# Will this change to a Trainium2 kernel pass its check?

The kernel runs 3 model parts in a row (qformer, siglip, santa) on the 8 cores of one Trainium2 chip. It is written with Tile and Bass and kept as a source tree under src/, which a build step joins into one file. The check builds it, runs it in the instruction-level simulator with the race detector on, and compares the outputs with a reference. The source before the change passes.

## The change

~~~diff
--- a/src/common/consts.py
+++ b/src/common/consts.py
@@ -1,17 +1,20 @@
+from concourse import mybir
 import ml_dtypes
 import numpy as np
 from src.common.arena import BF, F32
 class Consts:
     def __init__(self, k, put):
-        self.id32, self.ident = put("id32", [128, 128], F32), put("ident", [128, 128], BF)
-        self.ones = put("ones", [128, 128], BF)
+        self.ones, self.ident = put("ones", [128, 128], BF), put("ident", [128, 128], BF)
         self.epses = put("epses", [128, 2], F32)
-    def tables(self, nc):
+    def identity(self, k, s, ones):
+        s.pool.wait(ones)
+        how = dict(pattern=[[1, 128]], base=0, channel_multiplier=-1, compare_op=mybir.AluOpType.is_equal, fill=0.0)
+        s.pool.did(k.nc.gpsimd.affine_select(out=self.ident[:], in_=self.ones[:], **how))
+    def masks(self, nc):
         rows = np.zeros((8, 128), np.float32)
         rows[0::2, :64] = 1.0
         rows[1::2, 64:] = 1.0
-        half = nc.inline_tensor(rows.astype(ml_dtypes.bfloat16), name="half")
-        return nc.inline_tensor(np.eye(128, dtype=np.float32), name="eye"), half
+        return nc.inline_tensor(rows.astype(ml_dtypes.bfloat16), name="half")
     def fill(self, k, s):
         nc, pool = k.nc, s.pool
         for view, value in ((self.epses[:, 0:1], 1e-5), (self.epses[:, 1:2], 1e-6)):
--- a/src/common/setup.py
+++ b/src/common/setup.py
@@ -3,21 +3,15 @@
 from src.qformer import load as qformer_load
 def setup(k, p):
     nc, c, act, sp, take = k.nc, k.consts, k.nc.scalar, k.nc.sync, k.stream.take
-    eye, half = c.tables(nc)
+    half = c.masks(nc)
     with Section(k, "tokens") as s:
-        sem = take()
-        act.dma_start(out=c.id32[:], in_=eye[:, :]).then_inc(sem, 16)
-        s.counted(sem, 16, c.id32)
-        a = s.dve.did(nc.vector.memset(c.ones[:], 1.0))
-        b = s.dve.did(nc.vector.memset(k.warm.source[:], 1.0))
-        s.hand(c.ones, a)
-        s.hand(k.warm.source, b)
-        nc.vector.wait_ge(sem, 16)
-        s.dve.did(nc.vector.tensor_copy(c.ident[:], c.id32[:]))
-        for t, queue, (view, source) in zip(p.x_nat, (act, act, sp), qformer_load.tokens(k, p)):
+        for t, (view, source) in zip(p.x_nat, qformer_load.tokens(k, p)):
             sem = take()
-            queue.dma_start(out=view, in_=source).then_inc(sem, 16)
+            act.dma_start(out=view, in_=source).then_inc(sem, 16)
             s.counted(sem, 16, t)
+        ones = s.dve.did(nc.vector.memset(c.ones[:], 1.0))
+        s.dve.did(nc.vector.memset(k.warm.source[:], 1.0))
+        c.identity(k, s, ones)
     k.act_pid = act.partition_id()
     for t, view, source in qformer_load.value_weights(k, p):
         k.stream.load(t, (view, source), queue=act)
--- a/src/qformer/load.py
+++ b/src/qformer/load.py
@@ -33,7 +33,7 @@
     return [(p.w_v, p.w_v[:], blocks(k, "w_v")[:, :, own]), (p.row_v, p.row_v[:], k.ins["qformer_b_v"][own].unsqueeze(0))]
 def first(k, p, st):
     x = k.ins["qformer_x"]
-    src = k.ins["qformer_mem"].rearrange("(t p) f -> p t f", p=128)
+    src = k.ins["qformer_mem"].rearrange("(p t) f -> p t f", t=4)
     for t, cols in zip(p.mem_nat, (slice(0, 768), slice(768, 1408))):
         st.load(t, (t[:], src[:, :, cols]))
     st.load(p.x_own, (p.x_own[0:12, :], x[bass.ds(k.pid * 12, 12), :]), (p.x_own[12:32, :], x[bass.ds(k.pid * 20 + 96, 20), :]))
--- a/src/qformer/self_attention.py
+++ b/src/qformer/self_attention.py
@@ -31,10 +31,11 @@
     return keys, units, values, made
 def run(k, s, p, work, beside):
     keys, units, values, made = work
+    values(0)
     units = [(p.qz[:, u, :], p.kT_self[:], [keys, *units[u]]) for u in range(3)]
     groups = heads.whole(lambda t: p.v_self[:, t, :])
     nothing = lambda s: None
-    fill = [nothing, lambda s: values(0), lambda s: values(1), nothing, beside]
+    fill = [nothing, lambda s: values(1), nothing, nothing, beside]
     a = attend(k, s, units, 2, (groups, made), SCALE, SELF, k.attn.views(3, 2), heads.finish(k, s, p), fill)
     s.hand(p.mix_give, a)
 
--- a/src/schedule.py
+++ b/src/schedule.py
@@ -66,30 +66,30 @@
         k.x = Exchanges(k, names, [*p.shared(), *s.shared(), *t.shared(), k.y0_all, k.y1_all])
         setup(k, p)
         qformer_load.first(k, p, st)
+        qformer_load.later_vectors(k, k.stack3)
+        more_vectors(k, "vectors3", k.nc.sync, k.stack3)
+        extra = [*siglip_load.vectors(k, k.stack4), *santa_load.vectors(k, t, k.stack4)]
+        more_vectors(k, "vectors4", k.nc.sync, k.stack4, extra)
         qformer.self_half(k, p)
         st.after(p.mix_got[0])
         qformer_load.cross(k, p, st)
-        qformer_load.later_vectors(k, k.stack3)
-        more_vectors(k, "vectors3", k.nc.sync, k.stack3)
         qformer.first_out(k, p)
         qformer.cross_queries(k, p)
         st.after(p.x[0].all[-1])
         qformer_load.late(k, p, st)
         qformer_load.ffn_weights(k, p, st)
+        santa_load.loads(k, t, st, ("w_k",))
+        siglip_load.out_rest(k, st)
         qformer.cross_half(k, p)
-        extra = [*siglip_load.vectors(k, k.stack4), *santa_load.vectors(k, t, k.stack4)]
-        more_vectors(k, "vectors4", k.nc.sync, k.stack4, extra)
-        siglip_load.out_rest(k, st)
-        santa_load.loads(k, t, st, ("w_k",))
         qformer.second_out(k, p)
         st.after(p.x[1].all[-1])
         siglip_load.loads(k, s, st)
-        siglip_load.up_rest(k, s, st)
         qformer.ffn(k, p)
         pack(k, s)
         st.after(p.y.got[1])
         siglip_load.out_weights(k, s, st, slice(0, 4))
         siglip_load.down_rest(k, s, st)
+        siglip_load.up_rest(k, s, st)
         between(k, p, s)
         st.after(s.x[0].all[1])
         siglip_load.out_weights(k, s, st, slice(4, 8))
@@ -98,12 +98,12 @@
         natural(k, "y0_rows", p.y0T, p.y0, 6, (3,))
         st.after(s.mix_got)
         siglip_load.down_weights(k, s, st)
-        santa_load.loads(k, t, st, ("w_v",))
         siglip.out(k, s)
         st.after(s.x[1].all[1])
         santa_load.cache(k, "k_past", t.k_nat, st)
         for i in range(2):
             santa_load.half(k, st, "w_q", t.w_q, i)
+        santa_load.loads(k, t, st, ("w_v",))
         send(k, "y0", k.y0_all, p.y0, behind=s.x[1].all[1])
         siglip.ffn(k, s)
         santa.turn_keys(k, t)
~~~

## Review

The diff removes id32, builds ident on the Pool engine with affine_select, and no longer hands ones or warm.source out of the "tokens" section in src/common/setup.py. This look asks which lines in src read or write ident, ones, id32 and warm.source, and where hand, did and counted are defined.

~~~text
$ grep -rnE 'id32|ident\b|\.ones\b|warm\b|def (hand|did|counted|wait|after|load|take|tables|fill)\b|mem_nat' src
src/schedule.py:10:from src.common.warm import Warm
src/schedule.py:44:        self.stream, self.warm = Stream(self), Warm(put, BF)
src/common/turn.py:7:        ins = k.nc.tensor.transpose(ps[:, j, :], v, k.consts.ident[0:rows, 0:rows])
src/common/turn.py:14:        ins = k.nc.tensor.transpose(ps[:, 128 * j : 128 * j + 128], v, k.consts.ident[:])
src/common/norm.py:17:    nc, norm, ones = k.nc, k.norm, k.consts.ones
src/common/halves.py:34:                ins = k.nc.tensor.matmul(ps[:, 32 * lo : 32 * hi], lhsT=k.consts.ident[:], rhs=got[:, c, :], start=c == 0, stop=c == 7)
src/common/warm.py:4:        self.source = put("warm", [128, 512], dtype)
src/common/warm.py:5:def warm(k, n):
src/common/warm.py:7:        k.nc.tensor.matmul(k.arena.bank(BANK), lhsT=k.consts.ones[:], rhs=k.warm.source[:], start=True, stop=True)
src/common/lines.py:5:    def did(self, ins):
src/common/lines.py:9:    def wait(self, *marks):
src/common/lines.py:27:    def hand(self, tensor, *marks):
src/common/lines.py:32:    def counted(self, sem, total, *tensors):
src/common/stream.py:11:    def take(self):
src/common/stream.py:14:    def load(self, tensor, *parts, reads=(), run=RUN, queue=None):
src/common/stream.py:24:    def after(self, buffer):
src/common/setup.py:9:        act.dma_start(out=c.id32[:], in_=eye[:, :]).then_inc(sem, 16)
src/common/setup.py:10:        s.counted(sem, 16, c.id32)
src/common/setup.py:11:        a = s.dve.did(nc.vector.memset(c.ones[:], 1.0))
src/common/setup.py:12:        b = s.dve.did(nc.vector.memset(k.warm.source[:], 1.0))
src/common/setup.py:13:        s.hand(c.ones, a)
src/common/setup.py:14:        s.hand(k.warm.source, b)
src/common/setup.py:16:        s.dve.did(nc.vector.tensor_copy(c.ident[:], c.id32[:]))
src/common/consts.py:6:        self.id32, self.ident = put("id32", [128, 128], F32), put("ident", [128, 128], BF)
src/common/consts.py:7:        self.ones = put("ones", [128, 128], BF)
src/common/consts.py:9:    def tables(self, nc):
src/common/consts.py:15:    def fill(self, k, s):
src/common/vectors.py:24:        a = s.pe.did(k.nc.tensor.transpose(ps, self.raw[:], k.consts.ident[0 : self.rows, 0 : self.rows]))
src/common/attend.py:4:from src.common.warm import BANK
src/common/attend.py:13:    nc, ones, ident = k.nc, k.consts.ones, k.consts.ident
src/common/attend.py:36:        turned.append(dve.did(nc.vector.tensor_scalar(diag[:, u, :], ident[:], top, -1.0, ALU.mult, ALU.mult)))
src/qformer/self_attention.py:10:    nc, a, pe, act, ones = k.nc, k.arena, s.pe, s.act, k.consts.ones
src/qformer/layer.py:5:from src.common.warm import warm
src/qformer/layer.py:11:        warm(k, 5)
src/qformer/layer.py:41:        warm(k, 6)
src/qformer/layer.py:48:        warm(k, 7)
src/qformer/layer.py:56:        residual.close(k, s, p, ps, (a,), ("q_g_c", "q_b_c", "q_b_down"), [lambda s: warm(k, 2), lambda s: warm(k, 3)])
src/qformer/layer.py:58:        warm(k, 18)
src/qformer/layer.py:70:        warm(k, 16)
src/qformer/layer.py:75:    fill = [lambda s: warm(k, 2), lambda s: warm(k, 3), lambda s: warm(k, 4)]
(64 lines in all)
~~~

The grep showed hand and counted at src/common/lines.py lines 27 and 32, and 64 lines matched, so the list was cut at 40 and readers of mem_nat beyond it are not shown. Hazard one is a reader of ones or ident that no longer waits for its writer. This read asks what did, hand and counted record, and what the end of a Section releases.

~~~text
$ cat -n src/common/lines.py | sed -n '1,70p'
1	import re
2	class Line:
3	    def __init__(self, engine, sem):
4	        self.engine, self.sem, self.n = engine, sem, 0
5	    def did(self, ins):
6	        ins.then_inc(self.sem, 1)
7	        self.n += 1
8	        return self, self.n
9	    def wait(self, *marks):
10	        for line, n in marks:
11	            self.engine.wait_ge(line.sem, n)
12	    def touch(self, *places):
13	        for place in places:
14	            first = [slice(0, 1)] * (len(place.shape) - 1) + [slice(0, 2)]
15	            self.did(self.engine.memzero(place[tuple(first)]))
16	        self.settle()
17	    def settle(self):
18	        if self.n:
19	            self.engine.wait_ge(self.sem, self.n)
20	class Section:
21	    def __init__(self, k, name):
22	        self.k, self.name, self.done, self.handed = k, name, {}, set()
23	        nc = k.nc
24	        engines = {"pe": nc.tensor, "act": nc.scalar, "dve": nc.vector, "pool": nc.gpsimd}
25	        self.pe, self.act, self.dve, self.pool = (Line(e, k.sems[n]) for n, e in engines.items())
26	        self.lines = self.pe, self.act, self.dve, self.pool
27	    def hand(self, tensor, *marks):
28	        tensor = self.k.arena.psum[tensor] if isinstance(tensor, int) else tensor
29	        for line, n in marks:
30	            self.done.setdefault((line.sem, n), []).append(tensor[:])
31	        self.handed.add(tensor.name)
32	    def counted(self, sem, total, *tensors):
33	        self.done[(sem, total)] = [t[:] for t in tensors]
34	        self.handed.update(t.name for t in tensors)
35	    def __enter__(self):
36	        self.guard = self.k.tc.tile_critical(name=self.name, done=self.done)
37	        self.guard.__enter__()
38	        return self
39	    def __exit__(self, kind, value, trace):
40	        if kind is None:
41	            tensors = self.k.arena.tensors
42	            for line in self.lines:
43	                if not line.n:
44	                    continue
45	                body = " ".join(str(i) for i in self.k.nc.cur_bb.bb.instructions if str(i.engine) == str(line.engine.engine))
46	                named = dict.fromkeys(re.findall(r"sym_ap\(([^)]*)\)", body))
47	                rest = [tensors[n][:] for n in named if n in tensors and n not in self.handed]
48	                self.done.setdefault((line.sem, line.n), []).extend(rest)
49	        return self.guard.__exit__(kind, value, trace)
~~~

Section exit at src/common/lines.py lines 41 to 48 answers the last part of the question: an arena tensor not handed is marked done at the last count of each engine line that counted and names it. Hazard two is the moved later_vectors and more_vectors; src/common/vectors.py line 24 transposes a raw tile with ident. This read asks where raw, its PSUM slot and its copy are placed and waited for.

~~~text
$ cat -n src/common/vectors.py | sed -n '1,60p'
1	from src.common.arena import BF, F32
2	class Stack:
3	    def __init__(self, put, name, rows, dtype=BF):
4	        self.rows, self.used, self.at, self.parts = rows, 0, {}, []
5	        self.raw = put(name + "_raw", [rows, 128], dtype)
6	        self.cols, self.cols16 = put(name + "_cols", [128, rows], F32), put(name + "_cols16", [128, rows], BF)
7	    def add(self, name, src, rows, width=128, start=0, spread=None):
8	        if name not in self.at:
9	            n = 4 if spread else rows
10	            self.at[name] = (self.used, n)
11	            self.used += n
12	        first, step = spread or (0, 1)
13	        r0 = self.at[name][0] + first
14	        assert self.used <= self.rows, name
15	        out = self.raw[r0 : r0 + step * (rows - 1) + 1 : step, start : start + width]
16	        self.parts.append((out, src.rearrange("(r w) -> r w", w=width)))
17	    def reserve(self, name, n):
18	        self.at[name] = (self.used, n)
19	        self.used += n
20	        assert self.used <= self.rows, name
21	        return self.raw[self.used - n : self.used, :]
22	    def turn(self, k, s, bank):
23	        ps = k.arena.bank(bank, BF)[:, 0 : self.rows]
24	        a = s.pe.did(k.nc.tensor.transpose(ps, self.raw[:], k.consts.ident[0 : self.rows, 0 : self.rows]))
25	        s.dve.wait(a)
26	        s.dve.did(k.nc.vector.tensor_copy(self.cols16[:], ps))
27	        return s.dve.did(k.nc.vector.tensor_copy(self.cols[:], ps))
28	class Columns:
29	    def __init__(self, *stacks):
30	        self.stacks = stacks
31	    def find(self, name):
32	        return next((st.cols, *st.at[name]) for st in self.stacks if name in st.at)
33	    def cols(self, name, at, n):
34	        cols, c, _ = self.find(name)
35	        return cols[:, c + at : c + at + n]
36	    def col16(self, name, i):
37	        return next(st.cols16[:, st.at[name][0] + i : st.at[name][0] + i + 1] for st in self.stacks if name in st.at)
38	    def col(self, name, i=0, parts=128, start=0):
39	        cols, c, _ = self.find(name)
40	        return cols[start : start + parts, c + i : c + i + 1]
41	    def wide(self, name, width, lo=0, hi=None):
42	        cols, c, rows = self.find(name)
43	        hi = rows if hi is None else hi
44	        return cols[:, c + lo : c + hi].unsqueeze(2).broadcast_to([128, hi - lo, width])
~~~

The diff's schedule hunks sit in src/schedule.py, which also creates Stream and Warm at line 44. Hazard three is the stacks: vectors now made before self_half may share bytes with live tiles. This read asks where stack3 and stack4 are made and which sections run in which order.

~~~text
$ cat -n src/schedule.py | sed -n '28,107p'
28	        self.outs = a.region("outs", 24576)
29	        self.siglip = a.region("siglip", 29120)
30	        self.siglip_out = a.region("siglip_out", 20736)
31	        self.work = a.region("work", 62 * 1024)
32	        self.last = self.work.again(36 * 1024)
33	class State:
34	    def __init__(self, tc, ins, outs):
35	        self.tc, self.nc, self.ins, self.outs = tc, tc.nc, ins, outs
36	        self.arena = Arena(self.nc)
37	        self.memory = m = Memory(self.arena)
38	        put = m.kept.put
39	        self.sems = {n: tc.alloc_semaphore("line_" + n) for n in ("pe", "act", "dve", "pool")}
40	        self.consts, self.norm, self.attn = Consts(self, put), Norm(put), Scratch(put)
41	        self.stack, self.stack2, self.stack3, self.stack4 = (Stack(put, f"stack{i}", n) for i, n in enumerate((3, 21, 47, 100)))
42	        columns = Columns(self.stack, self.stack2, self.stack3, self.stack4)
43	        self.col, self.wide, self.cols, self.col16 = columns.col, columns.wide, columns.cols, columns.col16
44	        self.stream, self.warm = Stream(self), Warm(put, BF)
45	        self.y0_all = self.nc.dram_tensor("y0_all", [256, 768], BF)
46	        self.y1_all = self.nc.dram_tensor("y1_all", [256, 1152], BF)
47	        self.v_rows = self.nc.dram_tensor("v_rows", [12, 128], BF)
48	        self.w_rest = self.nc.dram_tensor("w_rest", [128, 1152], BF)
49	def between(k, p, s):
50	    with Section(k, "q_end") as sec:
51	        a = qformer.close(k, sec, p)
52	        siglip_residual.enter(k, sec, s, p.y0T, a)
53	    s.x[0].send(k)
54	def last(k, s, t):
55	    with Section(k, "s_end") as sec:
56	        santa_residual.enter(k, sec, t, s.y1T, siglip.close(k, sec, s))
57	    t.h.send(k)
58	    k.x.scatter("t_res", t.res_got[:], t.res_give[:].rearrange("p (s f) -> p s f", s=8))
59	def run(tc, ins, outs):
60	    k = State(tc, ins, outs)
61	    m, st = k.memory, k.stream
62	    p, s, t = QformerPlan(m), SiglipPlan(m), SantaPlan(m)
63	    with tc.manual_schedule():
64	        halves = [*p.x, p.y, *s.x, s.y, t.h]
65	        names = ["k", "v", "mix0", "mix1", "y0", "s_mix", "y1", "t_res", "t_q", "t_mix", "t_y", *[n for h in halves for n in h.names()]]
66	        k.x = Exchanges(k, names, [*p.shared(), *s.shared(), *t.shared(), k.y0_all, k.y1_all])
67	        setup(k, p)
68	        qformer_load.first(k, p, st)
69	        qformer.self_half(k, p)
70	        st.after(p.mix_got[0])
71	        qformer_load.cross(k, p, st)
72	        qformer_load.later_vectors(k, k.stack3)
73	        more_vectors(k, "vectors3", k.nc.sync, k.stack3)
74	        qformer.first_out(k, p)
75	        qformer.cross_queries(k, p)
76	        st.after(p.x[0].all[-1])
77	        qformer_load.late(k, p, st)
78	        qformer_load.ffn_weights(k, p, st)
79	        qformer.cross_half(k, p)
80	        extra = [*siglip_load.vectors(k, k.stack4), *santa_load.vectors(k, t, k.stack4)]
81	        more_vectors(k, "vectors4", k.nc.sync, k.stack4, extra)
82	        siglip_load.out_rest(k, st)
83	        santa_load.loads(k, t, st, ("w_k",))
84	        qformer.second_out(k, p)
85	        st.after(p.x[1].all[-1])
86	        siglip_load.loads(k, s, st)
87	        siglip_load.up_rest(k, s, st)
88	        qformer.ffn(k, p)
89	        pack(k, s)
90	        st.after(p.y.got[1])
91	        siglip_load.out_weights(k, s, st, slice(0, 4))
92	        siglip_load.down_rest(k, s, st)
93	        between(k, p, s)
94	        st.after(s.x[0].all[1])
95	        siglip_load.out_weights(k, s, st, slice(4, 8))
96	        siglip_load.up_weights(k, s, st)
97	        siglip.attention(k, s)
98	        natural(k, "y0_rows", p.y0T, p.y0, 6, (3,))
99	        st.after(s.mix_got)
100	        siglip_load.down_weights(k, s, st)
101	        santa_load.loads(k, t, st, ("w_v",))
102	        siglip.out(k, s)
103	        st.after(s.x[1].all[1])
104	        santa_load.cache(k, "k_past", t.k_nat, st)
105	        for i in range(2):
106	            santa_load.half(k, st, "w_q", t.w_q, i)
107	        send(k, "y0", k.y0_all, p.y0, behind=s.x[1].all[1])
~~~

src/schedule.py line 41 puts the stacks in m.kept, and line 80 builds extra from siglip_load.vectors and santa_load.vectors, whose targets these lines did not show. src/common/vectors.py lines 22 to 27 take the bank as a parameter, so the bank is not shown. This read asks what more_vectors does with extra, its queue, its waits and its bank.

~~~text
$ cat -n src/common/setup.py | sed -n '1,75p'
1	from src.common.lines import Section
2	from src.qformer import heads
3	from src.qformer import load as qformer_load
4	def setup(k, p):
5	    nc, c, act, sp, take = k.nc, k.consts, k.nc.scalar, k.nc.sync, k.stream.take
6	    eye, half = c.tables(nc)
7	    with Section(k, "tokens") as s:
8	        sem = take()
9	        act.dma_start(out=c.id32[:], in_=eye[:, :]).then_inc(sem, 16)
10	        s.counted(sem, 16, c.id32)
11	        a = s.dve.did(nc.vector.memset(c.ones[:], 1.0))
12	        b = s.dve.did(nc.vector.memset(k.warm.source[:], 1.0))
13	        s.hand(c.ones, a)
14	        s.hand(k.warm.source, b)
15	        nc.vector.wait_ge(sem, 16)
16	        s.dve.did(nc.vector.tensor_copy(c.ident[:], c.id32[:]))
17	        for t, queue, (view, source) in zip(p.x_nat, (act, act, sp), qformer_load.tokens(k, p)):
18	            sem = take()
19	            queue.dma_start(out=view, in_=source).then_inc(sem, 16)
20	            s.counted(sem, 16, t)
21	    k.act_pid = act.partition_id()
22	    for t, view, source in qformer_load.value_weights(k, p):
23	        k.stream.load(t, (view, source), queue=act)
24	    with Section(k, "setup") as s:
25	        k.pid = sp.partition_id()
26	        for i, (t, view, source) in enumerate(qformer_load.own_weights(k, p)):
27	            sem = take()
28	            sp.dma_start(out=view, in_=source).then_inc(sem, 16)
29	            s.counted(sem, 16, t)
30	            if i == 1:
31	                sem = take()
32	                for view, source in qformer_load.own_vectors(k, p, k.stack, half):
33	                    sp.dma_start(out=view, in_=source).then_inc(sem, 16)
34	                s.counted(sem, 16 * len(k.stack.parts), k.stack.raw)
35	        act.preload_act_table_set("natural_log_exp_and_others")
36	        c.fill(k, s)
37	        heads.zeros(k, s, p)
38	        for stack in (k.stack3, k.stack4):
39	            s.pool.settle()
40	            s.pool.did(nc.gpsimd.memset(stack.raw[:], 0.0))
41	    qformer_load.norm_vectors(k, k.stack2)
42	    more_vectors(k, "vectors2", act, k.stack2)
43	def more_vectors(k, name, queue, stack, extra=()):
44	    parts, sem = [*stack.parts, *[x for _, *xs in extra for x in xs]], k.stream.take()
45	    with Section(k, name) as s:
46	        for view, source in parts:
47	            queue.dma_start(out=view, in_=source).then_inc(sem, 16)
48	        s.counted(sem, 16 * len(parts), stack.raw, *[t for t, *_ in extra])
~~~

The diff moves values(0) ahead of attend in src/qformer/self_attention.py, and that file was in the grep result at line 10. Hazard four is a PSUM bank that values(0) writes while attend or an earlier reader still holds it, or a matmul that waits on something issued later. This read asks which bank, tiles and waits values uses and what made collects.

~~~text
$ cat -n src/qformer/self_attention.py | sed -n '1,55p'
1	from concourse import mybir
2	from src.common.attend import attend
3	from src.common.matmul import chain
4	from src.qformer import heads
5	from src.qformer.config import SCALE
6	from src.qformer.plan import SELF
7	ALU = mybir.AluOpType
8	ACT = mybir.ActivationFunctionType
9	def project(k, s, p):
10	    nc, a, pe, act, ones = k.nc, k.arena, s.pe, s.act, k.consts.ones
11	    kps, qps = a.bank(3)[:, 0:256], a.bank(4)[:, 0:256]
12	    vps = a.bank(6)[:, 0:256].rearrange("p (t c) -> p t c", c=128)
13	    m = pe.did(chain(nc, kps, [(p.w_k[:, j, :], p.xT[:, j, :]) for j in range(6)]))
14	    n = pe.did(chain(nc, qps, [(p.w_q[:, j, :], p.xT[:, j, :]) for j in range(6)]))
15	    turned = k.stack.turn(k, s, 6)
16	    s.hand(6, turned)
17	    for line in (act, s.dve, s.pool):
18	        line.wait(turned)
19	    act.wait(m)
20	    keys = act.did(nc.scalar.activation(p.kT_self[:], kps, ACT.Identity, bias=k.col("q_b_k")))
21	    act.wait(heads.mask_bias(k, s, p, k.col("q_b_q"), 0))
22	    m = n
23	    units = heads.queries(k, s, p, qps, m, lambda lo, hi: k.col("q_b_q", parts=hi - lo, start=lo), 0)
24	    made = []
25	    def values(t):
26	        chain(nc, vps[:, t, :], [(p.xT[:, j, 128 * t : 128 * t + 128], p.w_v[:, j, :]) for j in range(6)], stop=False)
27	        m = pe.did(nc.tensor.matmul(vps[:, t, :], lhsT=ones[0:1, :], rhs=p.row_v[:], start=False, stop=True))
28	        if t:
29	            act.wait(m)
30	            made.append(act.did(nc.scalar.copy(p.v_self[:], vps)))
31	    return keys, units, values, made
32	def run(k, s, p, work, beside):
33	    keys, units, values, made = work
34	    units = [(p.qz[:, u, :], p.kT_self[:], [keys, *units[u]]) for u in range(3)]
35	    groups = heads.whole(lambda t: p.v_self[:, t, :])
36	    nothing = lambda s: None
37	    fill = [nothing, lambda s: values(0), lambda s: values(1), nothing, beside]
38	    a = attend(k, s, units, 2, (groups, made), SCALE, SELF, k.attn.views(3, 2), heads.finish(k, s, p), fill)
39	    s.hand(p.mix_give, a)
~~~

more_vectors takes one semaphore, counts parts and has no transpose. In src/qformer/self_attention.py, turn at line 15 uses bank 6 as vps does; lines 17 and 18 make act, dve and pool wait on turned, not pe. This read asks whether attend, which run calls at line 38, makes pe wait for keys and units before its fill entries.

~~~text
$ cat -n src/common/attend.py | sed -n '1,60p'
1	from concourse import mybir
2	from src.common.arena import BF, F32
3	from src.common.matmul import chain
4	from src.common.warm import BANK
5	ALU = mybir.AluOpType
6	ACT = mybir.ActivationFunctionType
7	class Rings:
8	    def __init__(self, rows, shifted, sums, outputs):
9	        self.rows, self.shifted, self.sums, self.outputs = rows, shifted, sums, outputs
10	    def banks(self):
11	        return [*self.rows, *self.shifted, *self.sums, *self.outputs]
12	def attend(k, s, units, tiles, values, scale, rings, scratch, finish, fill=()):
13	    nc, ones, ident = k.nc, k.consts.ones, k.consts.ident
14	    pe, act, dve = s.pe, s.act, s.dve
15	    diag, pT, maxes, recip = scratch
16	    pieces = -(-tiles // 4)
17	    each = tiles // pieces
18	    groups, value_marks = values
19	    fill, read, turned, exped, freed, summed = list(fill), [], [], [], [], []
20	    def maxima(u):
21	        q, keys, ready = units[u]
22	        pe.wait(*ready)
23	        for c in range(pieces):
24	            i = u * pieces + c
25	            if i >= len(rings.rows):
26	                pe.wait(read[i - len(rings.rows)])
27	            ps = k.arena.bank(rings.rows[i % len(rings.rows)])[:, 0 : 128 * each]
28	            a = pe.did(nc.tensor.matmul(ps, lhsT=q, rhs=keys[:, 128 * each * c : 128 * each * (c + 1)], start=True, stop=True))
29	            dve.wait(a)
30	            read.append(dve.did(nc.vector.tensor_reduce(maxes[:, 2 * u + c : 2 * u + c + 1], ps, mybir.AxisListType.X, ALU.max)))
31	        top, a = maxes[:, 2 * u : 2 * u + 1], read[-1]
32	        if pieces == 2:
33	            dve.wait(a)
34	            a = dve.did(nc.vector.tensor_tensor(top, top, maxes[:, 2 * u + 1 : 2 * u + 2], ALU.max))
35	        dve.wait(a)
36	        turned.append(dve.did(nc.vector.tensor_scalar(diag[:, u, :], ident[:], top, -1.0, ALU.mult, ALU.mult)))
37	    def weights(u):
38	        q, keys, _ = units[u]
39	        pe.wait(turned[u])
40	        for c in range(pieces):
41	            i = u * pieces + c
42	            if i >= len(rings.shifted):
43	                pe.wait(exped[i - len(rings.shifted)])
44	            ps = k.arena.bank(rings.shifted[i % len(rings.shifted)])[:, 0 : 128 * each]
45	            shift = diag[:, u, :].unsqueeze(1).broadcast_to([128, each, 128])
46	            nc.tensor.matmul(ps, lhsT=ones[:], rhs=shift, start=True, stop=False)
47	            for t in range(each):
48	                at = 128 * (each * c + t)
49	                ins = nc.tensor.matmul(ps[:, 128 * t : 128 * t + 128], lhsT=keys[:, at : at + 128], rhs=q, start=False, stop=t == each - 1)
50	            a = pe.did(ins)
51	            act.wait(a)
52	            exped.append(act.did(nc.scalar.activation(pT[:, u, each * c : each * (c + 1), :], ps, ACT.Exp, scale=scale)))
53	    def weigh(u):
54	        if u >= len(rings.sums):
55	            pe.wait(summed[u - len(rings.sums)])
56	        if u >= len(rings.outputs):
57	            pe.wait(freed[u - len(rings.outputs)])
58	        total = k.arena.bank(rings.sums[u % len(rings.sums)])[:, 0:128]
59	        for c in range(pieces):
60	            pe.wait(exped[u * pieces + c])
~~~

Line 23 of src/qformer/self_attention.py calls heads.queries and line 21 heads.mask_bias; the lines read so far did not show whether either makes pe wait. Between turn and the moved values(0), such a wait could order bank 6. This look asks for each pe wait and each self_attention call under src/qformer, with the line places.

~~~text
$ grep -rnE 'pe\.wait|tensor\.wait_ge|self_attention\.|\.settle\(|\.touch\(|def (queries|mask_bias|finish|self_half)|for line in|Section\(' src/qformer
src/qformer/self_attention.py:17:    for line in (act, s.dve, s.pool):
src/qformer/layer.py:9:def self_half(k, p):
src/qformer/layer.py:10:    with Section(k, "q_in") as s:
src/qformer/layer.py:13:    with Section(k, "q_self") as s:
src/qformer/layer.py:14:        work = self_attention.project(k, s, p)
src/qformer/layer.py:15:        self_attention.run(k, s, p, work, lambda s: memory.turn(k, s, p, range(0, 1)))
src/qformer/layer.py:18:    with Section(k, "q_keys") as s:
src/qformer/layer.py:22:        s.pe.wait(*turned.values())
src/qformer/layer.py:23:    with Section(k, "q_out0") as s:
src/qformer/layer.py:33:    with Section(k, "q_cross_q") as s:
src/qformer/layer.py:44:    with Section(k, "q_cross") as s:
src/qformer/layer.py:45:        s.act.touch(k.attn.pT, k.attn.recip)
src/qformer/layer.py:46:        s.dve.touch(k.attn.diag, k.attn.maxes, p.mix_give)
src/qformer/layer.py:51:    with Section(k, "q_out1") as s:
src/qformer/layer.py:54:        s.dve.settle()
src/qformer/layer.py:62:    with Section(k, "q_ffn") as s:
src/qformer/layer.py:67:    with Section(k, "q_down") as s:
src/qformer/layer.py:73:    s.dve.touch(k.norm.near, p.r, p.y0T)
src/qformer/memory.py:13:            s.pe.wait(freed[g - len(TURN)])
src/qformer/memory.py:27:            s.pe.wait(turned[i // 4])
src/qformer/heads.py:4:def queries(k, s, p, ps, ready, bias, which):
src/qformer/heads.py:17:        s.pool.settle()
src/qformer/heads.py:19:def mask_bias(k, s, p, bias, which):
src/qformer/heads.py:20:    s.pool.settle()
src/qformer/heads.py:24:def finish(k, s, p):
src/qformer/cross_attention.py:8:    for line in (s.dve, s.act, s.pool):
src/qformer/cross_attention.py:11:def queries(k, s, p):
src/qformer/residual.py:14:            dve.settle()
src/qformer/residual.py:26:        dve.settle()
~~~

Line 22 of attend waits on ready before the first scores, and fill is not called before it; the grep shows project and run in one section (src/qformer/layer.py 13 to 15) and no pe.wait in heads.py. Bank 6 is therefore open. The schedule hunk moves st loads; src/common/stream.py holds load and after. This read asks whether moved loads could deadlock.

~~~text
$ cat -n src/common/stream.py | sed -n '1,50p'
1	SLOTS = 12
2	RUN = 768
3	def chunks(n, run=RUN):
4	    parts = -(-n // run)
5	    cuts = [n * i // parts for i in range(parts + 1)]
6	    return [slice(a, b) for a, b in zip(cuts, cuts[1:])]
7	class Stream:
8	    def __init__(self, k):
9	        self.k, self.turn, self.gate = k, 0, None
10	        self.ring = [k.tc.alloc_semaphore(f"ring{i}") for i in range(SLOTS)]
11	    def take(self):
12	        self.turn += 1
13	        return self.ring[(self.turn - 1) % SLOTS]
14	    def load(self, tensor, *parts, reads=(), run=RUN, queue=None):
15	        sem, queue = self.take(), queue or self.k.nc.sync
16	        gate, self.gate = self.gate, None
17	        tensors = [t[:] for t in (tensor, gate, *reads) if t is not None]
18	        pieces = [(v[..., c], x[..., c]) for v, x in parts for c in chunks(v.shape[-1], run)]
19	        with self.k.tc.tile_critical(name=f"load{self.turn}", done={(sem, 16 * len(pieces)): tensors}):
20	            if gate is not None:
21	                queue.keepalive_nop([queue.lower_ap(gate[:])])
22	            for view, source in pieces:
23	                queue.dma_start(out=view, in_=source).then_inc(sem, 16)
24	    def after(self, buffer):
25	        self.gate = buffer
~~~

The schedule hunk moves siglip_load.vectors, santa_load.vectors, up_rest, out_rest and loads, whose targets were not shown. Whether a target shares a region with a live qformer tile is still open. This look asks where those functions stand and where w_rest, mem_nat, w_v, up_rest and row tiles are placed.

~~~text
$ grep -rnE 'def (vectors|up_rest|out_rest|down_rest|loads|later_vectors|half|again|region|put)\b|w_rest|mem_nat|\.(w_up|up_rest|rest|row_\w+) = |\bw_v\b|\.again\(' src
src/schedule.py:32:        self.last = self.work.again(36 * 1024)
src/schedule.py:48:        self.w_rest = self.nc.dram_tensor("w_rest", [128, 1152], BF)
src/schedule.py:101:        santa_load.loads(k, t, st, ("w_v",))
src/common/arena.py:23:    def region(self, name, size):
src/common/arena.py:34:    def put(self, name, shape, dtype):
src/common/arena.py:38:    def again(self, offset=0):
src/qformer/self_attention.py:26:        chain(nc, vps[:, t, :], [(p.xT[:, j, 128 * t : 128 * t + 128], p.w_v[:, j, :]) for j in range(6)], stop=False)
src/qformer/plan.py:13:        self.w_q, self.w_k, self.w_v, self.w_cq = (p(n, [128, 6, 128], BF) for n in ("w_q", "w_k", "w_v", "w_cq"))
src/qformer/plan.py:16:        self.mem_nat = [p("mem_nat0", [128, 4, 768], BF), p("mem_nat1", [128, 4, 640], BF)]
src/qformer/plan.py:25:        self.w_up = p("w_up", [128, 6, 384], BF)
src/qformer/plan.py:28:        self.row_v = p("q_row_v", [1, 128], BF)
src/qformer/memory.py:11:        nat, first = (p.mem_nat[0], 0) if hi <= 6 else (p.mem_nat[1], 6)
src/qformer/load.py:21:def later_vectors(k, stack):
src/qformer/load.py:33:    return [(p.w_v, p.w_v[:], blocks(k, "w_v")[:, :, own]), (p.row_v, p.row_v[:], k.ins["qformer_b_v"][own].unsqueeze(0))]
src/qformer/load.py:37:    for t, cols in zip(p.mem_nat, (slice(0, 768), slice(768, 1408))):
src/santa/projections.py:13:    chain(nc, ps, [(p.h_own[:, j, :], p.w_v[:, j, :]) for j in range(16)], stop=False)
src/santa/plan.py:7:        p = m.early.again().put
src/santa/plan.py:8:        self.w_k, self.w_v = p("t_w_k", [128, 16, 128], BF), p("t_w_v", [128, 16, 128], BF)
src/santa/plan.py:12:        p = m.outs.again().put
src/santa/load.py:6:def loads(k, p, st, names, queue=None):
src/santa/load.py:10:def half(k, st, name, pair, i, queue=None):
src/santa/load.py:12:def vectors(k, p, stack):
src/siglip/pack.py:3:    w_q, w_k, w_v = p.w_raw
src/siglip/pack.py:7:            for out, src in ((slice(0, 72), raw[:, :, 72 * h : 72 * h + 72]), (slice(72, 108), w_v[:, :, 36 * i : 36 * i + 36])):
src/siglip/plan.py:11:        self.w_up = p("s_w_up", [128, 9, 512], BF)
src/siglip/plan.py:13:        p = m.early.again(24576).put
src/siglip/plan.py:21:        p = m.work.again().put
src/siglip/load.py:5:def loads(k, p, st):
src/siglip/load.py:6:    for t, name in zip(p.w_raw, ("w_q", "w_k", "w_v")):
src/siglip/load.py:10:def up_rest(k, p, st):
src/siglip/load.py:12:def down_rest(k, p, st):
src/siglip/load.py:17:def out_rest(k, st):
src/siglip/load.py:19:    out = k.w_rest.rearrange("(h r e) c -> h r e c", h=2, r=8)
src/siglip/load.py:20:    st.load(k.w_rest, *[(out[h], src[h, :, 64:72, :]) for h in range(2)], run=1152)
src/siglip/load.py:25:    rest = [(t[:, 4, :], k.w_rest[:, :])] if cores.stop == 8 else []
src/siglip/load.py:26:    st.load(t, *parts, *rest, reads=[k.w_rest] if rest else ())
src/siglip/load.py:27:def vectors(k, stack):
~~~

src/common/stream.py showed a ring of 12 semaphores and loads issued in program order on one queue by default, but not whether a moved load blocks, so deadlock stays open. The grep placed t.w_k and t.w_v in m.early.again() and a second santa pool in m.outs.again(). This read asks which tiles santa_load.vectors returns in extra.

~~~text
$ cat -n src/santa/load.py | sed -n '1,35p'
1	def blocks(k, name):
2	    return k.ins["santa_" + name].rearrange("(j p) c -> p j c", p=128)
3	def cache(k, name, t, st):
4	    src = k.ins["santa_" + name][:, 0, :, :].rearrange("b (p i) e -> p b (i e)", i=4)
5	    st.load(t, (t[0:80, :, :, :].rearrange("p b i e -> p b (i e)"), src))
6	def loads(k, p, st, names, queue=None):
7	    for name in names:
8	        t = getattr(p, name)
9	        st.load(t, (t[:], blocks(k, name)), queue=queue)
10	def half(k, st, name, pair, i, queue=None):
11	    st.load(pair[i], (pair[i][:], blocks(k, name)[:, 8 * i : 8 * i + 8, :]), queue=queue)
12	def vectors(k, p, stack):
13	    i = k.ins
14	    for n in ("g_a", "b_a"):
15	        stack.add("t_" + n, i["santa_" + n][:], 16)
16	    stack.add("t_b_q", i["santa_b_q"][:], 2)
17	    stack.add("t_b_k", i["santa_b_k"][:], 1)
18	    return [(p.rows, (p.rows[:, 0:128], i["santa_b_v"][:].unsqueeze(0)), (p.rows[:, 128:384], i["santa_b_o"][:].unsqueeze(0)))]
~~~

The same grep listed a vectors function at src/siglip/load.py line 27; the lines so far did not show which region holds the row tiles that extra fills. This look asks which region each row or bias tile of the plans under src lies in.

~~~text
$ grep -rnE '= m\.[a-z_]+(\.again\([^)]*\))?\.put|self\.[a-z_]*(row|bias|vec|norm)[a-z_, .]*= |a\.region\(|return \[' src
src/schedule.py:26:        self.kept = a.region("kept", 25 * 1024)
src/schedule.py:27:        self.early = a.region("early", 43520)
src/schedule.py:28:        self.outs = a.region("outs", 24576)
src/schedule.py:29:        self.siglip = a.region("siglip", 29120)
src/schedule.py:30:        self.siglip_out = a.region("siglip_out", 20736)
src/schedule.py:31:        self.work = a.region("work", 62 * 1024)
src/schedule.py:38:        put = m.kept.put
src/schedule.py:40:        self.consts, self.norm, self.attn = Consts(self, put), Norm(put), Scratch(put)
src/schedule.py:47:        self.v_rows = self.nc.dram_tensor("v_rows", [12, 128], BF)
src/common/halves.py:10:        return [f"{self.name}_{i}" for i in range(len(self.all))]
src/common/halves.py:27:        return [f"{self.name}_{i}" for i in range(2)]
src/common/stream.py:6:    return [slice(a, b) for a, b in zip(cuts, cuts[1:])]
src/common/vectors.py:4:        self.rows, self.used, self.at, self.parts = rows, 0, {}, []
src/common/attend.py:9:        self.rows, self.shifted, self.sums, self.outputs = rows, shifted, sums, outputs
src/common/attend.py:11:        return [*self.rows, *self.shifted, *self.sums, *self.outputs]
src/qformer/plan.py:12:        p = m.early.put
src/qformer/plan.py:19:        p = m.outs.put
src/qformer/plan.py:21:        p = m.kept.put
src/qformer/plan.py:24:        p = m.work.put
src/qformer/plan.py:28:        self.row_v = p("q_row_v", [1, 128], BF)
src/qformer/plan.py:29:        self.masked_bias = p("masked_bias", [128, 2], F32)
src/qformer/plan.py:46:        return [self.kT, self.v, *self.mix_got, *self.x[0].all, *self.x[1].all, *self.y.got]
src/qformer/load.py:7:    return [(t[:], k.ins["qformer_x"][lo:hi, :]) for t, (lo, hi) in zip(p.x_nat, ((0, 96), (96, 176), (176, 256)))]
src/qformer/load.py:30:    return [(t, t[:], blocks(k, n)[:, :, own]) for n, t in (("w_k", p.w_k), ("w_q", p.w_q))]
src/qformer/load.py:33:    return [(p.w_v, p.w_v[:], blocks(k, "w_v")[:, :, own]), (p.row_v, p.row_v[:], k.ins["qformer_b_v"][own].unsqueeze(0))]
src/qformer/heads.py:14:    return [a], [b], [c, d]
src/santa/plan.py:7:        p = m.early.again().put
src/santa/plan.py:10:        p = m.kept.put
src/santa/plan.py:11:        self.rows = p("t_rows", [1, 128 + 256], BF)
src/santa/plan.py:12:        p = m.outs.again().put
src/santa/plan.py:14:        p = m.last.put
src/santa/plan.py:26:        return [self.res_got, *self.h.all, self.q_got, self.mix_all, self.y_all]
src/santa/load.py:18:    return [(p.rows, (p.rows[:, 0:128], i["santa_b_v"][:].unsqueeze(0)), (p.rows[:, 128:384], i["santa_b_o"][:].unsqueeze(0)))]
src/build.py:152:        return [x.decode() for x in lines]
src/siglip/plan.py:9:        p = m.siglip.put
src/siglip/plan.py:13:        p = m.early.again(24576).put
src/siglip/plan.py:16:        p = m.siglip_out.put
src/siglip/plan.py:18:        p = m.kept.put
src/siglip/plan.py:21:        p = m.work.again().put
src/siglip/plan.py:34:        return [*self.x[0].all, *self.x[1].all, self.mix_got, *self.y.got]
~~~

The last look put t_rows in m.kept (src/santa/plan.py lines 10 and 11), but did not show where the siglip part of extra lands. The lines read show bank 6 open: values(0) follows turn on pe with no wait on turned. The question for the check is whether the race detector reports this bank.

## Verdict

1. The change builds ident on Pool, merges token queues, regroups mem_nat rows, moves loads, and moves values(0) from fill of attend to the start of run.
2. In src/qformer/self_attention.py, vps (line 12) and turn (line 15) both start at column 0 of bank 6. turn (src/common/vectors.py 24 to 27) transposes on pe; dve then copies from the bank to cols16 and cols.
3. Lines 17 and 18 make act, dve and pool wait on turned, not pe. hand(6, turned) fills the section's done table and its handed set (src/common/lines.py 27 to 31); it adds no wait inside q_self.
4. Before, attend ran maxima first: pe.wait(*ready) at src/common/attend.py 22 takes keys, which act made after waiting on turned. values(0), as a fill entry, likely followed that wait.
5. Now run calls values(0) before attend, in the same section (src/qformer/layer.py 13 to 15). The grep shows no pe.wait in heads.py, so the chain overwrites bank 6 while dve may still read it. This likely fires.
6. Ident and ones: lines.py 41 to 48 mark unhanded tensors done at the last count of each engine naming them; s.pool.wait(ones) orders the Pool read. t_rows lies in m.kept. Open, weighed lower: affine_select semantics, the mem_nat order, the siglip part of extra, and reordered loads with shared ring semaphores.
7. The unordered write against the dve reads weighs most: data race.

Forecast: data race.

## The check

~~~text
tile_stack_qformer_siglip_santa.py: 45 modules, 1585 lines
E   concourse.bass_interp.WorkerRaceCondition: Worker process crashed during simulation: 1 (exit code 1), 2 (exit code 1), 3 (exit code 1), 4 (exit code 1), 5 (exit code 1), 6 (exit code 1), 7 (exit code 1), 8 (exit code 1)
E   Worker 1 raised bass_rust.PsumBankConflict: PSUM bank conflict (core 0): DVE READ(bank6) and the earlier PE WRITE(bank6) both use PSUM bank 6, partitions 0-31, and nothing orders them: the earlier instruction is PE instruction #39 and engine DVE is only synchronized with PE instructions through #36. Two engines may not access one 2048-byte PSUM bank within the same 32-partition quadrant at the same time, reads included and whether or not their bytes overlap (here partitions 0-127 on PE and 0-127 on DVE): the bank is one single-ported RAM per partition and the hardware does not arbitrate. On trn2 the NEFF runs to completion and NRT reports TRAINIUM_NC_ERROR_TYPE_PSUM_COLLISION (NRT_EXEC_COMPLETED_WITH_ERR, code 1004), a colliding read can return corrupted data and a colliding Activation or DVE write is mostly dropped; measured for every pairing of a PE write, an Activation read or write and a DVE read or write in one block, clean across quadrants and across banks. Order the two with a semaphore wait, or put them on different banks. (neuron-cc's scheduler fences such pairs, in a pa
E   Prior Instruction I-410 :  PE Matmult out=[dt.float32@bank6_set:[[512, 128], [1, 128]]] in=[dt.bfloat16@timed_kernel/w_v_121_set+256:[[768, 128], [1, 128]], dt.bfloat16@timed_kernel/xT_138_set+512:[[1536, 128], [1, 128]]] start_tensor_calc=False stop_tensor_calc=False tile_size=(128, 128) tile_position=(0, 0)  layer=timed_kernel
E   Current Instruction I-393 : DVE TensorCopy wait:S[line_dve]>=5 out=[dt.bfloat16@timed_kernel/stack0_cols16_108_set:[[3, 128], [1, 3]]] in=[dt.bfloat16@bank6_set:[[1024, 128], [1, 3]]]  update:S[line_dve]++1 layer=timed_kernel
E   Prior WRITE AP: PhysicalAccessPattern(ap=[[512, 128], [1, 128]], offset=0, dtype=dt.float32, dynamic_ap_info=None, memref='bank6', memsetref='bank6_set', shape_register=None, bass_ap=None)
E   Current READ AP: PhysicalAccessPattern(ap=[[1024, 128], [1, 3]], offset=0, dtype=dt.bfloat16, dynamic_ap_info=None, memref='bank6', memsetref='bank6_set', shape_register=None, bass_ap=None)
E   Prior Instruction Traceback:
E     File "test_sim_stack_qformer_siglip_santa.py", line 1161, in test_tile_stack_qformer_siglip_santa
E       _rtest()
E     File "test_sim_stack_qformer_siglip_santa.py", line 867, in test_tile_stack_qformer_siglip_santa
E       _ret = tile_stack_qformer_siglip_santa_kernel(tc, ins, outs)
E     File "src/main.py:14, in tile_stack_qformer_siglip_santa_kernel
E       schedule__run(tc, ins, outs)
E     File "src/schedule.py:73, in schedule__run
E       qformer_layer__self_half(k, p)
E     File "src/qformer/layer.py:15, in qformer_layer__self_half
E       qformer_self_attention__run(k, s, p, work, lambda s: qformer_memory__turn(k, s, p, range(0, 1)))
E     File "src/qformer/self_attention.py:34, in qformer_self_attention__run
E       values(0)
E     File "src/qformer/self_attention.py:26, in values
E       common_matmul__chain(nc, vps[:, t, :], [(p.xT[:, j, 128 * t : 128 * t + 128], p.w_v[:, j, :]) for j in range(6)], stop=False)
E     File "src/common/matmul.py:4, in common_matmul__chain
E       ins = nc.tensor.matmul(out, lhsT=lhsT, rhs=rhs, start=start and i == 0, stop=stop and i == last)
E   Current Instruction Traceback:
E     File "test_sim_stack_qformer_siglip_santa.py", line 1161, in test_tile_stack_qformer_siglip_santa
E       _rtest()
E     File "test_sim_stack_qformer_siglip_santa.py", line 867, in test_tile_stack_qformer_siglip_santa
E       _ret = tile_stack_qformer_siglip_santa_kernel(tc, ins, outs)
E     File "src/main.py:14, in tile_stack_qformer_siglip_santa_kernel
E       schedule__run(tc, ins, outs)
E     File "src/schedule.py:73, in schedule__run
E       qformer_layer__self_half(k, p)
E     File "src/qformer/layer.py:14, in qformer_layer__self_half
E       work = qformer_self_attention__project(k, s, p)
E     File "src/qformer/self_attention.py:15, in qformer_self_attention__project
E       turned = k.stack.turn(k, s, 6)
E     File "src/common/vectors.py:26, in turn
E       s.dve.did(k.nc.vector.tensor_copy(self.cols16[:], ps))
E   (The other workers' errors are in this exception's `raised`, and on stderr.)
1 failed
~~~

## Finding the cause

The run named a conflict on bank 6: the DVE copy of turn at src/common/vectors.py line 26 against the PE chain of values(0), with nothing ordering them. A cure that orders pe after turned leaves values(0) early. This look asks which banks SELF, the rings, TURN and the warm BANK name, in case bank 6 has another user during attend.

~~~text
$ grep -rnE 'Rings\(|SELF|BANK|TURN|\.bank\(|\.turn\(|arena\.psum' src
src/common/turn.py:5:    ps = k.arena.bank(bank, BF)[:, 0 : n * rows].rearrange("p (j r) -> p j r", r=rows)
src/common/turn.py:12:    ps = k.arena.bank(bank, BF)[0:cols, 0 : 128 * n]
src/common/norm.py:23:    mean, var = (k.arena.bank(b)[:, 0:width] for b in (bank, bank + 1))
src/common/halves.py:31:        ps = k.arena.bank(bank)[:, 0 : 32 * self.cuts[-1]]
src/common/warm.py:1:BANK = 7
src/common/warm.py:7:        k.nc.tensor.matmul(k.arena.bank(BANK), lhsT=k.consts.ones[:], rhs=k.warm.source[:], start=True, stop=True)
src/common/lines.py:28:        tensor = self.k.arena.psum[tensor] if isinstance(tensor, int) else tensor
src/common/vectors.py:23:        ps = k.arena.bank(bank, BF)[:, 0 : self.rows]
src/common/ffn.py:7:    ps = [k.arena.bank(banks[m])[0:n, 0:256] for m, n in enumerate(blocks)]
src/common/ffn.py:27:        ps = k.arena.bank(banks[turn])[:, 0 : 256 * n]
src/common/out_proj.py:5:    ps = k.arena.bank(bank)[:, 0 : nb * 32].rearrange("p (j t) -> p j t", t=32)
src/common/attend.py:4:from src.common.warm import BANK
src/common/attend.py:27:            ps = k.arena.bank(rings.rows[i % len(rings.rows)])[:, 0 : 128 * each]
src/common/attend.py:44:            ps = k.arena.bank(rings.shifted[i % len(rings.shifted)])[:, 0 : 128 * each]
src/common/attend.py:58:        total = k.arena.bank(rings.sums[u % len(rings.sums)])[:, 0:128]
src/common/attend.py:71:        o = k.arena.bank(rings.outputs[u % len(rings.outputs)])
src/common/attend.py:89:            if bank != BANK:
src/common/carry.py:9:        ps = k.arena.bank(bank)
src/qformer/self_attention.py:6:from src.qformer.plan import SELF
src/qformer/self_attention.py:11:    kps, qps = a.bank(3)[:, 0:256], a.bank(4)[:, 0:256]
src/qformer/self_attention.py:12:    vps = a.bank(6)[:, 0:256].rearrange("p (t c) -> p t c", c=128)
src/qformer/self_attention.py:15:    turned = k.stack.turn(k, s, 6)
src/qformer/self_attention.py:39:    a = attend(k, s, units, 2, (groups, made), SCALE, SELF, k.attn.views(3, 2), heads.finish(k, s, p), fill)
src/qformer/layer.py:15:        self_attention.run(k, s, p, work, lambda s: memory.turn(k, s, p, range(0, 1)))
src/qformer/layer.py:19:        turned = memory.turn(k, s, p, range(1, 6))
src/qformer/layer.py:20:        inputs.turn_own(k, s, p, 3, k.stack2.turn(k, s, 4))
src/qformer/layer.py:40:        k.stack3.turn(k, s, 0)
src/qformer/layer.py:64:        k.stack4.turn(k, s, 5)
src/qformer/plan.py:5:SELF = Rings(rows=(0, 1), shifted=(2, 3), sums=(5,), outputs=(4,))
src/qformer/plan.py:6:CROSS = Rings(rows=(0, 1), shifted=(2, 3), sums=(5,), outputs=(4, 6))
src/qformer/plan.py:7:TURN = (7, 0, 1, 2)
src/qformer/memory.py:4:from src.qformer.plan import KEYS, TURN, VALUES
src/qformer/memory.py:12:        if g - len(TURN) in freed:
src/qformer/memory.py:13:            s.pe.wait(freed[g - len(TURN)])
src/qformer/memory.py:15:        ps, ins = turn_blocks(k, views, TURN[g % len(TURN)], 128)
src/qformer/memory.py:20:        if g + len(TURN) not in groups:
src/qformer/memory.py:21:            s.hand(TURN[g % len(TURN)], freed[g])
src/qformer/memory.py:28:        ins = k.nc.tensor.matmul(k.arena.bank(KEYS[h]), lhsT=p.w_ck[:, j, 64 * h : 64 * h + 128], rhs=p.memT[:, j, :], start=j == 0, stop=j == 10)
src/qformer/memory.py:31:    ps, bias, give = k.arena.bank(KEYS[h]), k.col(f"q_b_ck{h}"), p.k_give[h]
src/qformer/memory.py:44:        ps = k.arena.bank(bank)[:, 0:384].rearrange("p (t c) -> p t c", c=192)
(55 lines in all)
~~~

The message's tracebacks name lines 14 and 15 of src/qformer/layer.py, which lie in section q_self, where attend is called too; the earlier read of src/common/attend.py ended at line 60, so where fill entries are called and where values marks are waited for was not shown. This read asks at which points fill entries 0 to 4 run and which pe waits come before each.

~~~text
$ cat -n src/common/attend.py | sed -n '53,110p'
53	    def weigh(u):
54	        if u >= len(rings.sums):
55	            pe.wait(summed[u - len(rings.sums)])
56	        if u >= len(rings.outputs):
57	            pe.wait(freed[u - len(rings.outputs)])
58	        total = k.arena.bank(rings.sums[u % len(rings.sums)])[:, 0:128]
59	        for c in range(pieces):
60	            pe.wait(exped[u * pieces + c])
61	            pairs = [(ones[:], pT[:, u, t, :]) for t in range(each * c, each * (c + 1))]
62	            ins = chain(nc, total, pairs, start=c == 0, stop=c == pieces - 1)
63	        a = pe.did(ins)
64	        r = recip[:, 128 * (u % 4) : 128 * (u % 4) + 128]
65	        act.wait(a)
66	        a = act.did(nc.scalar.activation(r, total, ACT.Ln))
67	        summed.append(a)
68	        act.wait(a)
69	        inverse = act.did(nc.scalar.activation(r, r, ACT.Exp, scale=-1.0))
70	        pe.wait(*value_marks)
71	        o = k.arena.bank(rings.outputs[u % len(rings.outputs)])
72	        for rows, cols, value in groups(u):
73	            ins = chain(nc, o[rows, cols], [(value(t), pT[:, u, t, :]) for t in range(tiles)])
74	        a = pe.did(ins)
75	        freed.append(finish(u, o, r, (inverse, a)))
76	    n, lead = len(units), 1 if len(rings.rows) == 2 else 2
77	    for step in range(n + lead + 1):
78	        if step < n:
79	            maxima(step)
80	        if fill:
81	            fill.pop(0)(s)
82	        if 0 <= step - lead < n:
83	            weights(step - lead)
84	        if 0 <= step - lead - 1:
85	            weigh(step - lead - 1)
86	    last = [(rings.rows, read[-1]), (rings.shifted, exped[-1]), (rings.sums, summed[-1]), (rings.outputs, freed[-1])]
87	    for banks, mark in last:
88	        for bank in banks:
89	            if bank != BANK:
90	                s.hand(bank, mark)
91	    s.hand(k.attn.pT, (pe, pe.n))
92	    for t in (k.attn.diag, k.attn.maxes, k.attn.recip):
93	        s.hand(t, freed[-1])
94	    return freed[-1]
95	class Scratch:
96	    def __init__(self, put):
97	        self.diag, self.pT = put("a_diag", [128, 4, 128], BF), put("a_pT", [128, 24, 128], BF)
98	        self.maxes, self.recip = put("a_maxes", [128, 8], F32), put("a_recip", [128, 512], F32)
99	        self.tensors = [self.diag, self.pT, self.maxes, self.recip]
100	    def views(self, units, tiles):
101	        weights = self.pT[:, 0 : units * tiles, :].rearrange("p (u t) q -> p u t q", t=tiles)
102	        return self.diag, weights, self.maxes, self.recip
~~~

The earlier grep showed no pe.wait in src/qformer/heads.py, but not which engines queries and mask_bias run on or what their marks are. This read asks whether the work between turn and values(0) holds a wait that pe could share, and whether any of it depends on a later pe instruction.

~~~text
$ cat -n src/qformer/heads.py | sed -n '1,50p'
1	from concourse import mybir
2	ALU = mybir.AluOpType
3	ACT = mybir.ActivationFunctionType
4	def queries(k, s, p, ps, ready, bias, which):
5	    nc, act, dve, m = k.nc, s.act, s.dve, k.col("mask")
6	    low, up = slice(0, 64), slice(64, 128)
7	    dve.wait(ready)
8	    a = dve.did(nc.vector.tensor_scalar(p.qz[low, 0, :], ps[low, 0:128], bias(0, 64), None, ALU.add))
9	    act.wait(ready)
10	    b = act.did(nc.scalar.activation(p.qz[up, 1, :], ps[up, 128:256], ACT.Identity, bias=bias(64, 128)))
11	    c = dve.did(nc.vector.tensor_scalar(p.qz[low, 2, :], ps[low, 128:256], bias(0, 64), m[low, :], ALU.add, ALU.mult))
12	    masked = p.masked_bias[up, which : which + 1]
13	    d = act.did(nc.scalar.activation(p.qz[up, 2, :], ps[up, 0:128], ACT.Identity, bias=masked, scale=m[up, :]))
14	    return [a], [b], [c, d]
15	def zeros(k, s, p):
16	    for rows, u in ((slice(64, 128), 0), (slice(0, 64), 1)):
17	        s.pool.settle()
18	        s.pool.did(k.nc.gpsimd.memset(p.qz[rows, u, :], 0.0))
19	def mask_bias(k, s, p, bias, which):
20	    s.pool.settle()
21	    return s.pool.did(k.nc.gpsimd.tensor_tensor(p.masked_bias[:, which : which + 1], bias, k.col("mask"), ALU.mult))
22	def whole(value):
23	    return lambda u: [(slice(0, 128), slice(0, 128), value)]
24	def finish(k, s, p):
25	    nc, dve, m = k.nc, s.dve, k.col("mask")
26	    g = p.mix_give[:].rearrange("p s t -> p (s t)")
27	    def run(u, o, r, marks):
28	        dve.wait(*marks)
29	        if u < 2:
30	            rows = slice(64 * u, 64 * u + 64)
31	            return dve.did(nc.vector.tensor_tensor(g[rows, 128 * u : 128 * u + 128], o[rows, 0:128], r[rows, :], ALU.mult))
32	        for rows, cols in ((slice(0, 64), slice(128, 256)), (slice(64, 128), slice(0, 128))):
33	            a = dve.did(nc.vector.scalar_tensor_tensor(g[rows, cols], o[rows, 0:128], m[rows, :], r[rows, :], ALU.mult, ALU.mult))
34	        return a
35	    return run
~~~

The reads show SELF uses banks 0 to 5 and none of them is bank 6, TURN at index 0 uses bank 7, and heads.queries and mask_bias run on dve, act and pool with no pe wait. attend waits on value marks at line 70. The question for the check is whether making pe wait on turned orders bank 6 and lets the kernel pass.

The message names PSUM bank 6: the DVE TensorCopy to stack0_cols16 at src/common/vectors.py line 26 against the PE matmul of values(0) at src/qformer/self_attention.py line 26, with DVE synchronized with PE only through instruction 36 while the write is 39. turn puts the transpose in bank 6 on pe, and dve copies it out twice; vps lies in the same bank. Lines 17 and 18 make act, dve and pool wait on turned, but not pe. Before, attend called values(0) as a fill entry after maxima(0) and maxima(1), whose pe.wait(*ready) at src/common/attend.py line 22 takes keys, made by act after turned. The change's line 34, values(0) ahead of attend, lost that order, so nothing keeps pe from writing bank 6 before dve has read it.

~~~diff
--- a/src/qformer/self_attention.py
+++ b/src/qformer/self_attention.py
@@ -14,7 +14,7 @@
     n = pe.did(chain(nc, qps, [(p.w_q[:, j, :], p.xT[:, j, :]) for j in range(6)]))
     turned = k.stack.turn(k, s, 6)
     s.hand(6, turned)
-    for line in (act, s.dve, s.pool):
+    for line in (pe, act, s.dve, s.pool):
         line.wait(turned)
     act.wait(m)
     keys = act.did(nc.scalar.activation(p.kT_self[:], kps, ACT.Identity, bias=k.col("q_b_k")))
~~~

pe now waits for the second DVE copy before the values(0) chain, so the bank 6 conflict should be gone, with values(0) still ahead of the scores. turned depends on the earlier transpose, so the wait adds no cycle. The check likely passes; the other parts of the change stay unproven until the run.

~~~text
tile_stack_qformer_siglip_santa.py: 45 modules, 1585 lines
Relative error of output 0 in the simulator: 3.470e-03
Relative error of output 1 in the simulator: 4.524e-03
Relative error of output 2 in the simulator: 5.281e-03
1 passed
~~~

## Why

In src/qformer/self_attention.py, stack.turn transposes into PSUM bank 6 on pe, and dve then copies the result to cols16 and cols; vps, written by values, lies in the same bank. Lines 17 and 18 made act, dve and pool wait on turned, but not pe. The change called values(0) before attend, so its chain had no order against those dve copies. In the failing run, worker 1 reported a PsumBankConflict on bank 6 between the cols16 copy and the values(0) matmul. Adding pe to line 17 was the sole edit, and the run with it passed with values(0) still ahead of attend.

In these versions, the values(0) chain held in bank 6 when pe first waited on turned, directly or through keys in attend, and failed when pe did neither.

Read before the verdict: src/common/lines.py:1-70, src/common/vectors.py:1-60, src/schedule.py:28-107, src/common/setup.py:1-75, src/qformer/self_attention.py:1-55, src/common/attend.py:1-60, src/common/stream.py:1-50, src/santa/load.py:1-35.
